# Will this change to a Trainium2 kernel pass its check?

The kernel runs 3 model parts in a row (gpt2xl, stablelm, starcoder3) on the 8 cores of one Trainium2 chip. It is written with Tile and Bass and kept as a source tree under src/, which a build step joins into one file. The check builds it, runs it in the instruction-level simulator with the race detector on, and compares the outputs with a reference. The source before the change passes.

## The change

~~~diff
--- a/src/common/down.py
+++ b/src/common/down.py
@@ -2,7 +2,7 @@
 from src.common.context import BF16, F32
 def new_part(cx, width):
     cx.parts += 1
-    return cx.arena.tile("part", [128, width], BF16, cx.parts % 3)
+    return cx.arena.tile("part", [128, width], BF16, cx.parts % 2)
 def partial_rows(cx, part, hid, kt, weights, width, cut):
     for lo in range(0, width, cut):
         acc = cx.arena.bank("acc", [128, cut], F32)
--- a/src/common/stream.py
+++ b/src/common/stream.py
@@ -5,10 +5,11 @@
     def __init__(self, cx):
         self.cx, self.loads = cx, 0
         self.ring = [cx.tc.alloc_semaphore(f"stream{i}") for i in range(RING)]
-    def load(self, tile, pieces, queues=("sync",), after=None):
+    def load(self, tile, pieces, queues=("sync",), after=None, short=False):
         sem = self.ring[self.loads % RING]
         self.loads += 1
-        pieces = [p for piece in pieces for p in short_runs(*piece)]
+        if short:
+            pieces = [p for piece in pieces for p in short_runs(*piece)]
         with self.cx.tc.tile_critical(name=f"load{self.loads}", done={(sem, 16 * len(pieces)): [tile]}):
             if after is not None:
                 self.cx.nc.sync.keepalive_nop([self.cx.nc.sync.lower_ap(after)])
@@ -39,7 +40,7 @@
             pieces = []
             for index, src in sources:
                 pieces += tiled(t[(slice(None), slice(None), *index)], src[128 * lo : min(rows, 128 * hi)], min(rows, 128 * hi) - 128 * lo)
-            cx.stream.load(t, pieces, after=after)
+            cx.stream.load(t, pieces, after=after, short=True)
             self.tiles.append(t)
             self.parts += [t[:, k] for k in range(hi - lo)]
     def __getitem__(self, k):
--- a/src/gpt2xl/config.py
+++ b/src/gpt2xl/config.py
@@ -5,6 +5,7 @@
 LAST_HEAD = 24 * HEAD
 FF_OWN, FF_LOCAL = 768, 256
 TILES = TOKENS // 128
+STEPS = ((0, 1), (2, 3), (4, 5))
 CHUNKS = {"A": (0, 1), "B": (2, 3, 4, 5)}
 EPS = 1e-5
 KT = ktiles(D)
--- a/src/gpt2xl/ln1.py
+++ b/src/gpt2xl/ln1.py
@@ -1,7 +1,6 @@
 from src.common import evac, mm, norms
 from src.common.context import BF16, F32
-from src.gpt2xl.config import CHUNKS, D, EPS, KT, OWN, PIECES, ROW_CHUNKS, TILES, span
-SECOND = (2, 3, 4, 5, "own")
+from src.gpt2xl.config import D, EPS, KT, OWN, PIECES, ROW_CHUNKS, TILES
 def load(cx, st, tiles, queues=("sync",)):
     x = cx.ins["gpt2xl_x"]
     for j in tiles:
@@ -9,7 +8,7 @@
             t = st.x[j] = cx.arena.tile("xo", [96, D], BF16)
             cx.stream.load(t, [(t[OWN * i : OWN * i + OWN], x[cx.own(128 * i, OWN, OWN), :]) for i in range(TILES)], queues)
         else:
-            t = st.x[j] = cx.arena.tile("x", [128, D], BF16, j % 4)
+            t = st.x[j] = cx.arena.tile("x", [128, D], BF16, j)
             cx.stream.load(t, [(t, x[128 * j : 128 * j + 128, :])], queues)
 def start(cx, st):
     st.hT = cx.arena.tile("hT", [128, 13, 768], BF16)
@@ -23,14 +22,14 @@
         n = st.n[j] = cx.arena.tile("no" if j == "own" else "n", list(st.x[j].shape), BF16, 0 if j == "own" else j % 4)
         norms.normalize(cx, n, st.x[j], stats[i], act=i % 2 == 1)
         yield
-def columns(cx, st, name, ring):
+def columns(cx, st, js, ring):
     gain, bias = (lambda k: cx.vec("g_a", k)), (lambda k: cx.vec("b_a", k))
-    if name == "own":
+    if js == "own":
         yield from norms.rows_to_columns(cx, st.hTo, [(st.n["own"], 0)], PIECES, gain, bias, ring)
     else:
-        first, count = span(name)
-        tiles = [(st.n[j], 128 * j - first) for j in CHUNKS[name]]
-        yield from norms.rows_to_columns(cx, st.hT[:, :, first : first + count], tiles, PIECES, gain, bias, ring)
+        first = 128 * js[0]
+        tiles = [(st.n[j], 128 * j - first) for j in js]
+        yield from norms.rows_to_columns(cx, st.hT[:, :, first : first + 128 * len(js)], tiles, PIECES, gain, bias, ring)
 def residual(cx, st):
     st.xbT = cx.arena.tile("xbT", [128, 13, 96], F32)
     for g in (0, 7):
--- a/src/gpt2xl/mlp_down.py
+++ b/src/gpt2xl/mlp_down.py
@@ -17,7 +17,7 @@
     down.sum_in_columns(cx, y, local, boxes, [cx.consts.stack16] * len(js), KT)
     split_rows(lambda a, b, c: nc.vector.tensor_tensor(a, b, c, ALU.add), st.y0T[:, :, own], y, st.xd[:, :, own])
     yield
-    rows = st.rows[name] = cx.arena.tile("y0r", [n, D], BF16, 0 if name == "A" else 1 + js[0] // 2 % 2)
+    rows = st.rows[name] = cx.arena.tile("y0r" if name == "A" else "y0rB", [n, D], BF16, 0 if name == "A" else js[0] // 2 - 1)
     down.columns_to_rows(cx, rows, st.y0T[:, :, own], KT)
     for i, j in enumerate(js):
         box = st.y0[j]
--- a/src/gpt2xl/plan.py
+++ b/src/gpt2xl/plan.py
@@ -5,7 +5,7 @@
 from src.gpt2xl.config import CHUNKS, D, FF_LOCAL, FF_OWN, LAST_HEAD, QKV, own_span, span
 LN2_PHASES = {"A": ("attn", "attn"), "B": ("ob", "mlpA")}
 REGIONS = [
-    Region("x", 3200, "ln1", "qkv", 4), Region("n", 3200, "ln1", "qkv", 4), Region("xo", 3200, "ln1", "qkv"), Region("no", 3200, "ln1", "qkv"),
+    Region("x", 3200, "ln1", "qkv", 6), Region("n", 3200, "ln1", "qkv", 4), Region("xo", 3200, "ln1", "qkv"), Region("no", 3200, "ln1", "qkv"),
     Region("hT", 19968, "ln1", "qkv"), Region("hTo", 2496, "ln1", "qkv"), Region("xbT", 4992, "ln1", "ob"),
     Region("w3", 14976, "ln1", "qkv"), Region("w2", 3328, "ln1", "qkv"), Region("w24", 4992, "ln1", "qkv"), Region("wo", 41600, "ln1", "ob"),
     Region("wup", 19968, "ln1", "mlpB"), Region("wupL", 6656, "ln1", "mlpA"),
@@ -18,15 +18,15 @@
     Region("mask24", 1536, "qkv", "attn"), Region("keys24", 3072, "ln1", "qkv"), Region("tok24", 4, "ln1", "qkv"),
     Region("mixT", 2496, "ln1", "ob"), Region("h2o", 2496, "attn", "mlpA"),
     Region("hidA", 3072, "mlpA", "mlpA"), Region("hidB", 6144, "mlpB", "l3c"), Region("hidL", 384, "attn", "l3c"),
-    Region("part", 4096, "mlpA", "l3c", 3), Region("xd", 4992, "attn", "l3c"),
-    Region("y0T", 2496, "mlpA", "l3c"), Region("y0r", 3200, "mlpA", "l3c", 3),
+    Region("part", 4096, "mlpA", "l3c", 2), Region("xd", 4992, "attn", "l3c"),
+    Region("y0T", 2496, "mlpA", "l3c"), Region("y0r", 3200, "mlpA", "l3c"), Region("y0rB", 3200, "l3b", "l3c", 2),
     Region("bv", 384, "ln1", "qkv"), Region("bkv", 256, "ln1", "qkv"),
     *(Region("ln2" + c + s, n * own_span(c)[1] * 13, *LN2_PHASES[c]) for c in CHUNKS for s, n in (("_x", 4), ("_t", 4), ("_sq", 2))),
     *(Region("ln2" + c + s, 4 * own_span(c)[1], *LN2_PHASES[c]) for c in CHUNKS for s in ("_mean", "_rstd", "_bits")),
 ]
 BOXES = {"kv24": ([96, 8, 128], "ln1", "attn"), "mix": ([128, 8, QKV], "ln1", "ob"), "h2A": ([128, 8, 13, 32], "ln1", "mlpA")}
 MIDDLE_BOXES = {"h2B": ([128, 8, 13, 64], "ob", "mlpB"), **{f"part{j}": ([128, D], "ob", "mlpA") for j in (0, 1)},
-                **{f"y0_{j}": ([128, D], "ob", "l3c") for j in (0, 1)}}
+                "y0_0": ([128, D], "ob", "l3a"), "y0_1": ([128, D], "ob", "l2n")}
 LATE_BOXES = {f"part{j}": ([128, D], "l3a", "l3c") for j in range(2, 6)}
 PUSHES, MIDDLE_PUSHES, LATE_PUSHES = 1 + 6 + 1, 1 + 2 + 2, 8
 def early_vectors(cx):
--- a/src/gpt2xl/qkv.py
+++ b/src/gpt2xl/qkv.py
@@ -1,6 +1,6 @@
 from src.common import evac, mm
 from src.common.context import ALU, BF16, F32
-from src.gpt2xl.config import CHUNKS, KP, QKV, span
+from src.gpt2xl.config import KP, QKV
 def start(cx, st):
     nc = cx.nc
     st.q01, st.q2, *st.k = (cx.arena.tile("qk", [128, 768], BF16, i) for i in range(5))
@@ -15,8 +15,8 @@
     yield
 def scaled(cx, out, in_, bias):
     cx.nc.vector.tensor_scalar(out, in_, bias, 0.125, ALU.add, ALU.mult)
-def chunk(cx, st, name):
-    first, count = span(name)
+def chunk(cx, st, js):
+    first, count = 128 * js[0], 128 * len(js)
     cols, w, v = slice(first, first + count), st.w3, cx.vec
     lhs = {"q01": lambda k: w[k][:, 0, 0:128], "k01": lambda k: w[k][:, 1, 0:128], "q2": lambda k: st.w2[:, k, :]}
     for m, at in lhs.items():
@@ -31,7 +31,7 @@
             scaled(cx, st.q2[0:64, cols], acc[0:64], v("q2")[0:64])
             evac.shift(cx, st.k[2][0:64, cols], acc[64:128], v("q2")[64:128], act=True)
         yield
-    for j in CHUNKS[name]:
+    for j in js:
         acc = cx.arena.bank("acc", [128, QKV], F32)
         mm.accumulate(cx, acc, [(st.hT[:, k, 128 * j : 128 * j + 128], w[k][:, 2, :]) for k, _ in KP])
         cx.nc.vector.tensor_tensor(st.v[:, j, :], acc, st.bv, ALU.add)
--- a/src/schedule.py
+++ b/src/schedule.py
@@ -7,11 +7,11 @@
 from src.common.stream import Stream
 from src.common.weave import by_hand, chain, run as run_stages, weave
 from src.gpt2xl import attention, head24, ln1, ln2, mlp_down, mlp_up, oproj, plan, qkv
-from src.gpt2xl.config import D
+from src.gpt2xl.config import D, STEPS
 from src.stablelm import down as down2, gate_up, norm as norm2, output as output2, plan as plan2
 from src.stablelm.config import D as D2
 from src.starcoder3 import cache, mix, norm as norm3, oproj as oproj3, plan as plan3, qkv as qkv3, scores
-PHASES = ["ln1", "qkv", "attn", "ob", "mlpA", "mlpB", "l2a", "l2b", "l3a", "l3b", "l3c"]
+PHASES = ["ln1", "qkv", "attn", "ob", "mlpA", "mlpB", "l2n", "l2a", "l2b", "l3a", "l3b", "l3c"]
 RINGS = {"acc": [(0, 1), (1, 1)], "tr": [(2, 1)], "mix": [(3, 1)], "wide": [(4, 2), (6, 2)], "half": [(4, 1), (6, 1)],
          "quad": [(4, 1), (5, 1), (6, 1), (7, 1)], "triple": [(4, 3)], "pair": [(0, 2)]}
 BOXES2 = plan2.BOXES | plan3.EARLY_BOXES
@@ -32,13 +32,18 @@
         layers(cx)
 def layers(cx):
     nc = cx.nc
-    st, st2, st3 = SimpleNamespace(x={}, x2={}, hid={}, sums={}, mix={}, rows={}), SimpleNamespace(wgu=[]), SimpleNamespace()
+    st, st2, st3 = SimpleNamespace(x={}, x2={}, hid={}, sums={}, mix={}, rows={}), SimpleNamespace(wgu=[], parts=[]), SimpleNamespace()
     ln1.load(cx, st, (0, 1))
     cx.consts, cx.vec = Consts(cx), Vectors()
     vectors = [cx.vec.load(cx, "vec0", plan.early_vectors(cx), "scalar")]
     plan.small_loads(cx, st)
     plan.qkv_loads(cx, st)
-    ln1.load(cx, st, (2, 3))
+    ln1.load(cx, st, (2, 3, 4, 5))
+    ln1.load(cx, st, ("own",), ("scalar",))
+    vectors += [cx.vec.load(cx, f"vec{i + 1}", v(cx), "scalar") for i, v in enumerate((plan.late_vectors, plan2.vectors, plan3.vectors))]
+    plan.last_head_loads(cx, st)
+    plan.o_loads(cx, st)
+    plan.up_loads(cx, st)
     ln1.start(cx, st)
     cx.ex = Exchange(cx)
     cx.ex.open(tiles(cx, plan.BOXES), plan.PUSHES)
@@ -46,25 +51,7 @@
     oproj.start(cx, st)
     head24.start(cx, st)
     with by_hand(cx):
-        run_stages(ln1.statistics(cx, st, (0, 1), 0))
-        cx.vec.turn(cx, vectors[0])
-        ln1.load(cx, st, (4, 5, "own"))
-        plan.last_head_loads(cx, st)
-        vectors += [cx.vec.load(cx, f"vec{i + 1}", v(cx), "sync") for i, v in enumerate((plan.late_vectors, plan2.vectors, plan3.vectors))]
-        plan.o_loads(cx, st)
-        plan.up_loads(cx, st)
-        run_stages(ln1.columns(cx, st, "A", "quad"), qkv.third_head(cx, st))
-        second = ln1.statistics(cx, st, ln1.SECOND, 2)
-        weave(qkv.chunk(cx, st, "A"), second)
-        weave(chain(ln1.columns(cx, st, "B", "acc"), ln1.columns(cx, st, "own", "acc")), attention.tiles(cx, st, (0, 1)))
-        weave(qkv.chunk(cx, st, "B"), chain(head24.project(cx, st), ln1.residual(cx, st)))
-        for v in vectors[1:]:
-            cx.vec.turn(cx, v)
-        plan.down_loads(cx, st)
-        ln2.start(cx, st)
-        mlp_up.start(cx, st)
-        weave(attention.tiles(cx, st, (2, 3, 4, 5)), chain(head24.attend(cx, st), oproj.chunk(cx, st, "A"), ln2.chunk(cx, st, "A")))
-        run_stages(mlp_up.local(cx, st, "A"))
+        first_half(cx, st, st2, st3, vectors)
         gathered = nc.dram_tensor("y0_gathered", [4, 128, D], BF16)
         gathered1 = nc.dram_tensor("y1_gathered", [2, 128, D2], BF16)
         cx.ex.open(tiles(cx, plan.MIDDLE_BOXES), plan.MIDDLE_PUSHES)
@@ -77,22 +64,45 @@
         weave(mlp_up.chunk(cx, st, "B"), mlp_down.finish(cx, st, "A", (0, 1)))
         plan2.gate_up_loads(cx, st2, (2, 3), after=st.y0[1])
         plan2.down_loads(cx, st2)
-        plan3.qkv_loads(cx, st3)
+        plan3.query_loads(cx, st3)
         cx.ex.open(tiles(cx, BOXES2), plan2.PUSHES + plan3.EARLY_PUSHES)
         run_stages(norm2.run(cx, st2, st.y0), gate_up.run(cx, st2))
-        plan3.value_loads(cx, st3)
+        plan3.key_loads(cx, st3)
         qkv3.rotation(cx, st3)
         cache.start(cx, st3)
         run_stages(down2.run(cx, st2, ("spec16", "spec8")))
-        run_stages(cache.run(cx, st3))
+        plan3.value_loads(cx, st3, after=cx.ex.boxes["spec8"])
         plan3.o_loads(cx, st3)
         cx.ex.open(tiles(cx, BOXES3) | {"y0_rest": gathered[:], "y1_gathered": gathered1[:]}, plan.LATE_PUSHES + plan2.LATE_PUSHES + plan3.PUSHES)
-        weave(chain(norm3.run(cx, st3, st.y0[0]), qkv3.run(cx, st3)), mlp_down.tile(cx, st, "B", 2))
-        weave(chain(norm3.residual(cx, st3), scores.queries(cx, st3), scores.new_keys(cx, st3), scores.run(cx, st3)), mlp_down.tile(cx, st, "B", 3))
-        weave(mix.run(cx, st3), chain(mlp_down.finish(cx, st, "B", (2, 3)), mlp_down.tile(cx, st, "B", 4)))
-        weave(chain(mix.columns(cx, st3), oproj3.run(cx, st3)), chain(mlp_down.tile(cx, st, "B", 5), output2.run(cx, st2, st.rows["A"])))
-        run_stages(mlp_down.finish(cx, st, "B", (4, 5)))
+        third_layer(cx, st, st2, st3)
     cx.ex.close()
+def first_half(cx, st, st2, st3, vectors):
+    a, b, c = STEPS
+    run_stages(ln1.statistics(cx, st, a, 0))
+    cx.vec.turn(cx, vectors[0])
+    run_stages(ln1.columns(cx, st, a, "quad"), qkv.third_head(cx, st))
+    weave(qkv.chunk(cx, st, a), ln1.statistics(cx, st, b, 2))
+    run_stages(ln1.columns(cx, st, b, "acc"))
+    weave(qkv.chunk(cx, st, b), (attention.tiles(cx, st, a), 2), ln1.statistics(cx, st, c, 4))
+    run_stages(ln1.columns(cx, st, c, "acc"))
+    weave(qkv.chunk(cx, st, c), (attention.tiles(cx, st, b), 2), ln1.statistics(cx, st, ("own",), 6))
+    plan.down_loads(cx, st)
+    plan3.key_value_loads(cx, st3)
+    for v in vectors[1:]:
+        cx.vec.turn(cx, v)
+    ln2.start(cx, st)
+    mlp_up.start(cx, st)
+    head = chain(ln1.columns(cx, st, "own", "acc"), head24.project(cx, st), ln1.residual(cx, st), head24.attend(cx, st))
+    weave(attention.tiles(cx, st, c), (chain(head, oproj.chunk(cx, st, "A"), ln2.chunk(cx, st, "A")), 2))
+    run_stages(mlp_up.local(cx, st, "A"))
+def third_layer(cx, st, st2, st3):
+    weave(norm3.run(cx, st3, st.y0[0]), cache.run(cx, st3))
+    weave(qkv3.run(cx, st3), mlp_down.tile(cx, st, "B", 2))
+    weave(chain(norm3.residual(cx, st3), scores.queries(cx, st3), scores.new_keys(cx, st3), scores.run(cx, st3)),
+          chain(output2.run(cx, st2, st.rows["A"]), mlp_down.tile(cx, st, "B", 3)))
+    weave(mix.run(cx, st3), chain(mlp_down.finish(cx, st, "B", (2, 3)), mlp_down.tile(cx, st, "B", 4)))
+    weave(chain(mix.columns(cx, st3), oproj3.run(cx, st3)), mlp_down.tile(cx, st, "B", 5))
+    run_stages(mlp_down.finish(cx, st, "B", (4, 5)))
 def tiles(cx, boxes):
     return {n: cx.arena.tile("box_" + n, s, BF16) for n, (s, _, _) in boxes.items()}
 def shape_bytes(shape):
--- a/src/stablelm/config.py
+++ b/src/stablelm/config.py
@@ -11,4 +11,6 @@
     if m < 12:
         return [(128 * m, 128, 0)]
     return [(1536, 64, 0), (0, 64, 64)] if m == 12 else [(128 * m - Y0, 128, 0)]
+GATE, TAIL, UP = 0, FF_OWN, FF_OWN + 64
+WIDTH = UP + FF_OWN
 
--- a/src/stablelm/gate_up.py
+++ b/src/stablelm/gate_up.py
@@ -1,17 +1,19 @@
 from src.common import mm
 from src.common.context import ACT, ALU, BF16, F32
-from src.stablelm.config import FF_OWN, TOKENS
+from src.stablelm.config import FF_OWN, GATE, TAIL, TOKENS, UP
 def run(cx, st):
     nc = cx.nc
     st.hid = cx.arena.tile("hid2", [128, 6, 256], BF16)
     nc.gpsimd.memset(st.hid[:, :, TOKENS:], 0.0)
+    for t in st.parts:
+        nc.vector.tensor_copy(t[:, :, TAIL : TAIL + 64], t[:, :, UP + FF_OWN - 64 :])
     project = lambda out, col: mm.accumulate(cx, out, [(st.wgu[k][:, col : col + 128], st.hT[:, k, :]) for k in range(16)])
     for m in range(6):
         both = m < 5
         acc = cx.arena.bank("acc", [128, 2, TOKENS], F32)
-        project(acc[:, 0], 128 * m)
+        project(acc[:, 0], GATE + 128 * m)
         if both:
-            project(acc[:, 1], FF_OWN + 64 + 128 * m)
+            project(acc[:, 1], UP + 128 * m)
         rows = slice(0, 128 if both else 64)
         up = acc[:, 1] if both else acc[64:128, 0]
         act = cx.arena.tile("silu", [128, TOKENS], F32, m % 2)
--- a/src/stablelm/plan.py
+++ b/src/stablelm/plan.py
@@ -1,33 +1,31 @@
 from src.common.arena import Region
 from src.common.context import BF16
 from src.common.stream import Weights, tiled
-from src.stablelm.config import D, FF_OWN, Y0
+from src.stablelm.config import D, FF_OWN, GATE, UP, WIDTH, Y0
 EIGHT = ("core_a", "core_b", "hbm")
 SHARDS = {"stablelm_w_gate": (None, EIGHT), "stablelm_w_up": (None, EIGHT), "stablelm_w_down": (EIGHT, None)}
 REGIONS = [
-    Region("wgu", 16 * 1408 * 2, "mlpA", "l2a"), Region("wdn2", 6 * D * 2, "mlpA", "l2b"),
-    Region("n2", 3200, "l2a", "l2a", 2), Region("h2T", 16 * 192 * 2, "l2a", "l2a"),
+    Region("wgu", 16 * WIDTH * 2, "mlpA", "l2a"), Region("wdn2", 6 * D * 2, "mlpA", "l2b"),
+    Region("n2", 3200, "l2n", "l2n", 2), Region("h2T", 16 * 192 * 2, "l2n", "l2a"),
     Region("silu", 768, "l2a", "l2a", 2), Region("hid2", 6 * 256 * 2, "l2a", "l2b"),
     Region("y1T", 1024, "l3c", "l3c"), Region("y1r", 4096, "l3c", "l3c"),
 ]
-BOXES = {"d2_0": ([128, D], "l2a", "l3c"), "d2_1": ([128, D], "l2a", "l3c")}
+BOXES = {"d2_0": ([128, D], "l2n", "l3c"), "d2_1": ([128, D], "l2n", "l3c")}
 PUSHES, LATE_PUSHES = 2, 2
 def vectors(cx):
     return [(n + "2", [(0, 0, v[:Y0]), (25, 0, v[Y0 + 384 :]), (26, 0, v[Y0 : Y0 + 384])]) for n in "gb" for v in [cx.ins[f"stablelm_{n}_m"]]]
 def gate_up_loads(cx, st, parts, after=None):
-    ins, half, row_bytes = cx.ins, FF_OWN, 2 * 2 * FF_OWN
-    columns = [("w_gate", 0, half, 0), ("w_up", half - 64, half, half), ("w_up", 0, half - 64, half + 64)]
     for lo, hi in ((4 * p, 4 * p + 4) for p in parts):
-        t = cx.arena.tile("wgu", [128, hi - lo, 2 * half], BF16, at=lo * row_bytes)
+        t = cx.arena.tile("wgu", [128, hi - lo, WIDTH], BF16, at=lo * WIDTH * 2)
         pieces = []
-        for name, a, b, at in columns:
-            w, out = ins["stablelm_" + name], slice(at, at + b - a)
+        for name, at in (("w_gate", GATE), ("w_up", UP)):
+            w, out = cx.ins["stablelm_" + name], slice(at, at + FF_OWN)
             if lo < 12:
-                pieces += tiled(t[:, :, out], w[128 * lo : 128 * hi, a:b], 128 * (hi - lo))
+                pieces += tiled(t[:, :, out], w[128 * lo : 128 * hi], 128 * (hi - lo))
             else:
-                pieces += [(t[0:64, 0, out], w[1536:Y0, a:b]), (t[64:128, 0, out], w[Y0 + 384 :, a:b])]
-                pieces += tiled(t[:, 1:4, out], w[Y0 : Y0 + 384, a:b], 384)
-        cx.stream.load(t, pieces, after=after)
+                pieces += [(t[0:64, 0, out], w[1536:Y0]), (t[64:128, 0, out], w[Y0 + 384 :])] + tiled(t[:, 1:4, out], w[Y0 : Y0 + 384], 384)
+        cx.stream.load(t, pieces, after=after, short=True)
+        st.parts.append(t)
         st.wgu += [t[:, k] for k in range(hi - lo)]
 def down_loads(cx, st):
     st.wdn = Weights(cx, "wdn2", [D], [((), cx.ins["stablelm_w_down"][:, :])], FF_OWN, (3,), pad=False)
--- a/src/starcoder3/cache.py
+++ b/src/starcoder3/cache.py
@@ -1,13 +1,11 @@
 from src.common import evac, mm
 from src.common.context import BF16
-from src.starcoder3.plan import cache_pieces
-from src.starcoder3.config import BLOCKS, HEAD, KEYS, PAIRS, PAST
+from src.starcoder3.config import BLOCKS, KEYS, PAIRS, PAST
 def start(cx, st):
     st.kT = cx.arena.tile("kT3", [128, PAIRS, KEYS], BF16)
 def run(cx, st):
     for i in range(PAIRS):
-        k = cx.arena.tile("kn", [128, BLOCKS, HEAD], BF16, i % 2)
-        cx.stream.load(k, cache_pieces(k, cx.ins["starcoder3_k_past"], i))
+        k = st.kn[i]
         turned = cx.arena.bank("wide", [128, BLOCKS, 128], BF16)
         for b in range(BLOCKS):
             mm.transpose(cx, turned[:, b, :], k[:, b, :])
--- a/src/starcoder3/plan.py
+++ b/src/starcoder3/plan.py
@@ -7,9 +7,9 @@
     "w_q": (None, EIGHT), "b_q": (EIGHT,), "w_k": (None, EIGHT), "b_k": (EIGHT,), "w_v": (None, EIGHT), "b_v": (EIGHT,),
     "k_past": (EIGHT, None, None, None), "v_past": (EIGHT, None, None, None), "w_o": (None, EIGHT), "b_o": (EIGHT,)}.items()}
 REGIONS = [
-    Region("wq3", 24 * OWN_COLS * 2, "l2a", "l3a"), Region("wkv3", 24 * 64 * 2, "l2a", "l3a"), Region("wo3", 24 * OWN_COLS * 2, "l3a", "l3c"),
-    Region("kn", BLOCKS * 128 * 2, "l2b", "l2b", 2), Region("kT3", PAIRS * KEYS * 2, "l2b", "l3b"), Region("v3", BLOCKS * 128 * 2, "l2b", "l3c", PAIRS),
-    Region("rot", 256, "l2b", "l3b"), Region("sgn", 4, "l2b", "l2b"), Region("bo3", OWN_COLS * 2, "l2b", "l3b"),
+    Region("wq3", 24 * OWN_COLS * 2, "l2a", "l3a"), Region("wkv3", 24 * 64 * 2, "attn", "l3a"), Region("wo3", 24 * OWN_COLS * 2, "l3a", "l3c"),
+    Region("kn", BLOCKS * 128 * 2, "l2b", "l3a", 6), Region("kT3", PAIRS * KEYS * 2, "l2b", "l3b"), Region("v3", BLOCKS * 128 * 2, "l2b", "l3c", PAIRS),
+    Region("rot", 256, "l2b", "l3b"), Region("sgn", 4, "l2b", "l3a"), Region("bo3", OWN_COLS * 2, "l2b", "l3b"),
     Region("x3T", 768, "l3a", "l3b"), Region("h3T", 1152, "l3a", "l3a"), Region("x3r", D * 2, "l3b", "l3b"), Region("x3o", OWN_COLS * 4, "l3b", "l3c"),
     *(Region("ln3" + n, size, "l3a", "l3a") for n, size in (("_c", 1536), ("_sq", 768), ("_t", 1536), ("_mean", 96), ("_rstd", 96), ("_bits", 96))),
     Region("q3T", 3 * TOKENS * 2, "l3a", "l3a"), Region("kv3T", TOKENS * 2, "l3a", "l3a"), Region("q3r", 448 * 2, "l3a", "l3b"),
@@ -17,7 +17,7 @@
     Region("p3", KEYS * 2, "l3b", "l3c", 2), Region("pt3", BLOCKS * 128 * 2, "l3c", "l3c", 2), Region("ptl", 256, "l3c", "l3c", 2),
     Region("mix3", 144, "l3c", "l3c"), Region("mix3r", OWN_COLS * 2, "l3c", "l3c"), Region("m3T", 24 * TOKENS * 2, "l3c", "l3c"), Region("y2o", OWN_COLS * 2, "l3c", "l3c"),
 ]
-EARLY_BOXES = {"spec16": ([128, Y1], "l2a", "l3a"), "spec8": ([64, Y1], "l2a", "l3a")}
+EARLY_BOXES = {"spec16": ([128, Y1], "l2n", "l3a"), "spec8": ([64, Y1], "l2n", "l3a")}
 BOXES = {"q3": ([24, OWN_COLS], "l3a", "l3b"), "kv3": ([1, 3, 2, 8, 32], "l3a", "l3c"), "m3": ([24, 8, OWN_COLS], "l3a", "l3c"),
          "y2": ([24, 8, OWN_COLS], "l3a", "l3c")}
 EARLY_PUSHES, PUSHES = 2, 2 + 1 + 1
@@ -25,17 +25,22 @@
     v = {k[11:]: a for k, a in cx.ins.items() if k.startswith("starcoder3_")}
     return [("g3", [(0, 0, v["g_a"])]), ("b3", [(0, 0, v["b_a"])]), ("bq3", [(0, 0, v["b_q"])]), ("bkv3", [(0, 0, v["b_k"]), (0, 32, v["b_v"])]),
             *((n, [(0, 0, v[n][0]), (1, 0, v[n][0])]) for n in ("cos", "sin"))]
-def qkv_loads(cx, st):
+def query_loads(cx, st):
+    st.wq = Weights(cx, "wq3", [OWN_COLS], [((), cx.ins["starcoder3_w_q"][:, :])], D, (12,))
+def key_value_loads(cx, st):
     ins = cx.ins
-    st.wq = Weights(cx, "wq3", [OWN_COLS], [((), ins["starcoder3_w_q"][:, :])], D, (12,))
     st.wkv = Weights(cx, "wkv3", [2, 32], [((i,), ins["starcoder3_" + n][:, :]) for i, n in enumerate(("w_k", "w_v"))], D)
 def cache_pieces(dst, cache, i):
     src = cache[i // 2, i % 2].rearrange("(p b) e -> p b e", b=BLOCKS)
     return [(dst[:, a:b], src[:, a:b]) for a, b in ((0, 4), (4, 8), (8, 11))]
-def value_loads(cx, st):
+def key_loads(cx, st):
+    st.kn = [cx.arena.tile("kn", [128, BLOCKS, HEAD], BF16, i) for i in range(PAIRS)]
+    for i, k in enumerate(st.kn):
+        cx.stream.load(k, cache_pieces(k, cx.ins["starcoder3_k_past"], i))
+def value_loads(cx, st, after):
     st.v = [cx.arena.tile("v3", [128, BLOCKS, HEAD], BF16, i) for i in range(PAIRS)]
     for i in range(PAIRS):
-        cx.stream.load(st.v[i], cache_pieces(st.v[i], cx.ins["starcoder3_v_past"], i))
+        cx.stream.load(st.v[i], cache_pieces(st.v[i], cx.ins["starcoder3_v_past"], i), after=after if i == 0 else None)
     st.bo = cx.arena.tile("bo3", [TOKENS, OWN_COLS], BF16)
     cx.stream.load(st.bo, [(st.bo, cx.ins["starcoder3_b_o"][:].partition_broadcast(TOKENS))])
 def o_loads(cx, st):
~~~

## Review

The memory placement comes first. How does the arena place regions?

~~~text
$ cat -n src/common/arena.py | sed -n '1,67p'
1	import random
2	from dataclasses import dataclass
3	PARTITION_BYTES = 212_480
4	BANK_BYTES = 2048
5	@dataclass(frozen=True)
6	class Region:
7	    name: str
8	    bytes: int
9	    first: str
10	    last: str
11	    slots: int = 1
12	    @property
13	    def span(self):
14	        return -(-self.bytes // 32) * 32 * self.slots
15	def place(regions, live, rank):
16	    placed, offsets, top = [], {}, 0
17	    for r in sorted(regions, key=rank):
18	        a, b = live[r.name]
19	        at = 0
20	        for lo, hi, first, last in placed:
21	            if first <= b and a <= last and lo < at + r.span:
22	                at = max(at, hi)
23	        offsets[r.name] = at
24	        top = max(top, at + r.span)
25	        placed.append((at, at + r.span, a, b))
26	        placed.sort()
27	    return offsets, top
28	def fit(regions, phases, tries=400):
29	    live = {r.name: (phases.index(r.first), phases.index(r.last)) for r in regions}
30	    best = None
31	    for seed in range(tries):
32	        shake = random.Random(seed)
33	        weight = {r.name: r.span * (1 + (seed > 0) * shake.uniform(-0.6, 0.6)) for r in regions}
34	        offsets, top = place(regions, live, lambda r: (-weight[r.name], r.name))
35	        if best is None or top < best[1]:
36	            best = offsets, top
37	        if top <= PARTITION_BYTES:
38	            return best
39	    raise AssertionError(f"SBUF plan needs {best[1]} bytes per partition")
40	class Arena:
41	    def __init__(self, tc, stack, regions, phases, rings):
42	        self.regions = {r.name: r for r in regions}
43	        self.offsets, self.top = fit(regions, phases)
44	        self.sbuf = stack.enter_context(tc.sbuf_pool(name="arena", bufs=1))
45	        self.psum = stack.enter_context(tc.psum_pool(name="banks", bufs=1))
46	        self.rings, self.turn, self.made = rings, dict.fromkeys(rings, 0), 0
47	    def tile(self, name, shape, dtype, slot=0, at=0):
48	        r = self.regions[name]
49	        size = dtype_bytes(dtype)
50	        for n in shape[1:]:
51	            size *= n
52	        assert at + size <= r.bytes and slot < r.slots, (name, shape, at + size, r.bytes)
53	        self.made += 1
54	        where = self.offsets[name] + slot * (r.span // r.slots) + at
55	        return self.sbuf.tile(list(shape), dtype, offset=where, name=f"{name}_{self.made}", tag=f"{name}_{self.made}")
56	    def bank(self, ring, shape, dtype):
57	        runs = self.rings[ring]
58	        first, count = runs[self.turn[ring] % len(runs)]
59	        self.turn[ring] += 1
60	        size = dtype_bytes(dtype)
61	        for n in shape[1:]:
62	            size *= n
63	        assert size <= count * BANK_BYTES, (ring, shape)
64	        self.made += 1
65	        return self.psum.tile(list(shape), dtype, offset=first * BANK_BYTES, name=f"{ring}_{self.made}", tag=f"{ring}_{self.made}")
66	def dtype_bytes(dtype):
67	    return 4 if "32" in str(dtype) else 2
~~~

Lines 15 to 39 place regions by phase intervals. The weave helper is wanted as well, since by_hand decides the order of engines. Which lines stand in weave.py, and how do chain, weave with a pair, and by_hand behave?

~~~text
$ grep -rnE . src/common/weave.py
1:from concourse import mybir
2:ORDERED = {mybir.EngineType.PE, mybir.EngineType.Activation, mybir.EngineType.DVE}
3:def by_hand(cx):
4:    return cx.tc.manual_schedule(engines=ORDERED)
5:def chain(*stages):
6:    for s in stages:
7:        yield from s
8:def run(*stages):
9:    for s in stages:
10:        for _ in s:
11:            pass
12:def weave(*stages):
13:    live = [s if isinstance(s, tuple) else (s, 1) for s in stages]
14:    while live:
15:        for s in list(live):
16:            for _ in range(s[1]):
17:                if next(s[0], live) is live:
18:                    live.remove(s)
19:                    break
~~~

arena.py lines 53 to 55 give each tile a fixed offset with its own tag. What do the docs say about tiles at a fixed offset that overlap, and about release of a tile?

~~~text
$ grep -rnE 'offset=|overlap|released?\b' docs
(library or docs, not printed)
~~~

The doc page 02-tile.md covers offset tiles. What does it say of a use of a tile after an overlapping one was made or written?

~~~text
$ cat -n docs/trainium-docs/programming-models/02-tile.md | sed -n '24,100p'
(library or docs, not printed)
~~~

By 02-tile.md line 48, the first write to a tile is held back until every tile written before it on the same bytes has been used for the last time, so a wrong interval can close a cycle rather than corrupt data. The changed order runs output2 beside scores while y1T and y1r start at l3c. What do the lines of src/stablelm/output.py do?

~~~text
$ grep -rnE . src/stablelm
src/stablelm/down.py:1:from src.common import down
src/stablelm/down.py:2:from src.common.context import BF16
src/stablelm/down.py:3:from src.stablelm.config import D, DOWN_CUT, KT_HID
src/stablelm/down.py:4:def run(cx, st, boxes):
src/stablelm/down.py:5:    for j in (0, 1):
src/stablelm/down.py:6:        part = down.new_part(cx, D)
src/stablelm/down.py:7:        yield from down.partial_rows(cx, part, lambda k, r: st.hid[:r, k, 128 * j : 128 * j + 128], KT_HID, st.wdn, D, DOWN_CUT)
src/stablelm/down.py:8:        if j == 0:
src/stablelm/down.py:9:            for name, rows in zip(boxes, (slice(1, 33, 2), slice(33, 49, 2))):
src/stablelm/down.py:10:                cx.ex.gather_rows(cx.ex.boxes[name], part[rows, :])
src/stablelm/down.py:11:        cx.ex.scatter_rows(cx.ex.boxes[f"d2_{j}"], part)
src/stablelm/norm.py:1:from src.common import norms
src/stablelm/norm.py:2:from src.common.context import BF16
src/stablelm/norm.py:3:from src.stablelm.config import EPS, PIECES, REPEATS, ROW_CHUNKS, TOKENS, Y0
src/stablelm/norm.py:4:def run(cx, st, y0):
src/stablelm/norm.py:5:    tiles = []
src/stablelm/norm.py:6:    x = [y0[0], y0[1][:64]]
src/stablelm/norm.py:7:    stats = yield from norms.row_stats(cx, x, ROW_CHUNKS, EPS, 0)
src/stablelm/norm.py:8:    for j, s in enumerate(stats):
src/stablelm/norm.py:9:        n = cx.arena.tile("n2", [x[j].shape[0], Y0], BF16, j)
src/stablelm/norm.py:10:        norms.normalize(cx, n, x[j], s, act=j == 1)
src/stablelm/norm.py:11:        tiles.append((n, 128 * j))
src/stablelm/norm.py:12:    yield
src/stablelm/norm.py:13:    st.hT = cx.arena.tile("h2T", [128, 16, TOKENS], BF16)
src/stablelm/norm.py:14:    yield from norms.rows_to_columns(cx, st.hT, tiles, PIECES, lambda k: cx.vec("g2", k), lambda k: cx.vec("b2", k), "quad", REPEATS)
src/stablelm/config.py:1:from src.common.context import ktiles
src/stablelm/config.py:2:TOKENS, D, FF_OWN, EPS = 192, 2048, 704, 1e-6
src/stablelm/config.py:3:Y0 = 1600
src/stablelm/config.py:4:ROW_CHUNKS = [(400 * i, 400 * i + 400) for i in range(4)] + [(0, D - Y0)]
src/stablelm/config.py:5:PIECES = [[(128 * k, 128, 0)] for k in range(12)] + [[(1536, 64, 0), (384, 64, 64)]] + [[]] * 3
src/stablelm/config.py:6:REPEATS = [(0, 13), (1, 14), (2, 15)]
src/stablelm/config.py:7:KT_HID = ktiles(FF_OWN)
src/stablelm/config.py:8:COLUMNS = ktiles(D)
src/stablelm/config.py:9:DOWN_CUT = 512
src/stablelm/config.py:10:def y0_columns(m):
src/stablelm/config.py:11:    if m < 12:
src/stablelm/config.py:12:        return [(128 * m, 128, 0)]
src/stablelm/config.py:13:    return [(1536, 64, 0), (0, 64, 64)] if m == 12 else [(128 * m - Y0, 128, 0)]
src/stablelm/output.py:1:from src.common import down, evac
src/stablelm/output.py:2:from src.common.context import BF16, F32
(111 lines in all)
~~~

The scores side of that weave is needed too. Which tiles ending at l3b does src/starcoder3/scores.py still read late?

~~~text
$ grep -rnE . src/starcoder3/scores.py
1:from src.common import evac, mm, softmax
2:from src.common.context import BF16, F32
3:from src.starcoder3.config import HEAD, KEYS, PAIRS, PAST, ROUNDS, SCALE
4:def queries(cx, st):
5:    turned = cx.arena.bank("tr", [128, 3, 24], BF16)
6:    for h in range(3):
7:        mm.transpose(cx, turned[:, h], cx.ex.boxes["q3"][:, HEAD * h : HEAD * h + HEAD])
8:    st.qp = cx.arena.tile("qp", [128, PAIRS, 32], BF16)
9:    cx.nc.gpsimd.memset(st.qp, 0.0)
10:    for h in range(3):
11:        out = st.qp[:, :, 4 * h : 4 * h + 4].rearrange("e (t v) r -> e v r t", v=2)
12:        evac.copy(cx, out, turned[:, h].rearrange("e (v r t) -> e v r t", v=2, r=4))
13:    yield
14:def new_keys(cx, st):
15:    kv, one = cx.ex.boxes["kv3"], cx.consts.ones[0:1, 0:1]
16:    acc = cx.arena.bank("tr", [128, PAIRS], F32)
17:    for i in range(PAIRS):
18:        row = kv[:, i // 2, 0, 4 * (i % 2) : 4 * (i % 2) + 4, :].rearrange("u r c -> u (r c)")
19:        cx.nc.tensor.matmul(acc[:, i : i + 1], row, one, start=True, stop=True)
20:    keys = cx.arena.tile("kn3", [128, PAIRS], BF16)
21:    evac.copy(cx, keys, acc)
22:    acc = cx.arena.bank("tr", [128, PAIRS], F32)
23:    cx.nc.tensor.matmul(acc, st.rot, keys, start=True, stop=True)
24:    evac.copy(cx, st.kT[:, :, PAST], acc)
25:    yield
26:def run(cx, st):
27:    st.p = []
28:    for n, pairs in enumerate(ROUNDS):
29:        rows = 32 * len(pairs)
30:        s = cx.arena.bank("triple", [128, KEYS], F32)
31:        for at, i in enumerate(pairs):
32:            for lo in range(0, KEYS, 512):
33:                hi = min(KEYS, lo + 512)
34:                cx.nc.tensor.matmul(s[32 * at : 32 * at + 32, lo:hi], st.qp[:, i], st.kT[:, i, lo:hi], start=True, stop=True)
35:        p = cx.arena.tile("p3", [rows, KEYS], BF16, n)
36:        low, sums = (cx.arena.tile("small", [rows, 1], F32, 2 * n + q) for q in (0, 1))
37:        softmax.exponentials(cx, p, sums, s[:rows], SCALE, low)
38:        cx.nc.vector.reciprocal(sums, sums)
39:        cx.nc.vector.tensor_scalar_mul(p, p, sums)
40:        st.p.append(p)
(41 lines in all)
~~~

The residual of norm3 runs in the same weave, and y0_0 now ends at l3a. Which stage reads y0 in src/starcoder3/norm.py?

~~~text
$ grep -rnE . src/starcoder3/norm.py
1:from src.common import down, evac, mm, norms
2:from src.common.context import ALU, BF16, F32
3:from src.stablelm.config import COLUMNS, y0_columns
4:from src.starcoder3.config import D, EPS, KT, OWN_COLS, TOKENS, Y1
5:def run(cx, st, y0):
6:    nc, c = cx.nc, cx.consts
7:    x = cx.arena.bank("acc", [128, 16, TOKENS], F32)
8:    residual = lambda m: [(y0[0:48, col : col + n], c.ident[0:48, 1:48:2], slice(base, base + n)) for col, n, base in y0_columns(m)]
9:    boxes = [(cx.ex.boxes["spec16"], 0), (cx.ex.boxes["spec8"], 16)]
10:    down.sum_in_columns(cx, x, residual, boxes, [c.stack16, c.stack8], COLUMNS)
11:    st.x = cx.arena.tile("x3T", [128, 16, TOKENS], BF16)
12:    evac.copy(cx, st.x, x, act=False)
13:    yield
14:    st.h = cx.arena.tile("h3T", [128, 24, TOKENS], BF16)
15:    work = cx.arena.tile("ln3_c", [128, 16, TOKENS], F32)
16:    yield from norms.columns(cx, st.h, st.x, work, KT, D, EPS, cx.vec("g3", 0, 24), cx.vec("b3", 0, 24), "ln3")
17:def residual(cx, st):
18:    nc = cx.nc
19:    turned = cx.arena.bank("wide", [TOKENS, Y1], BF16)
20:    for m, col, n in COLUMNS:
21:        mm.transpose(cx, turned[:, col : col + n], st.x[:, m, :])
22:    rows = cx.arena.tile("x3r", [TOKENS, D], BF16)
23:    evac.copy(cx, rows[:, :Y1], turned)
24:    evac.copy(cx, rows[:, Y1:], turned[:, : D - Y1])
25:    st.xo = cx.arena.tile("x3o", [TOKENS, OWN_COLS], F32)
26:    nc.vector.tensor_tensor(st.xo, rows[:, cx.own(0, OWN_COLS, OWN_COLS)], st.bo, ALU.add)
27:    yield
~~~

The part ring drops to two slots. How do the partial_rows and sum_in_columns functions of src/common/down.py use engines and parts?

~~~text
$ grep -rnE . src/common/down.py
1:from src.common import evac, mm
2:from src.common.context import BF16, F32
3:def new_part(cx, width):
4:    cx.parts += 1
5:    return cx.arena.tile("part", [128, width], BF16, cx.parts % 3)
6:def partial_rows(cx, part, hid, kt, weights, width, cut):
7:    for lo in range(0, width, cut):
8:        acc = cx.arena.bank("acc", [128, cut], F32)
9:        mm.accumulate(cx, acc, [(hid(k, r), weights[k][:r, lo : lo + cut]) for k, _, r in kt])
10:        evac.copy(cx, part[:, lo : lo + cut], acc)
11:        yield
12:def sum_in_columns(cx, out, first, boxes, stacks, columns):
13:    nc = cx.nc
14:    for m, col, n in columns:
15:        for i, (lhsT, rhs, rows) in enumerate(first(m)):
16:            nc.tensor.matmul(out[rows, m, :], lhsT, rhs, start=i == 0 or rows.start > 0, stop=True, skip_group_check=True)
17:        for i, ((box, at), stack) in enumerate(zip(boxes, stacks)):
18:            cols = slice(at, at + stack.shape[1])
19:            nc.tensor.matmul(out[:n, m, cols], box[:, col : col + n], stack, start=False, stop=True, skip_group_check=True)
20:def columns_to_rows(cx, out, x, columns):
21:    n = x.shape[2]
22:    turned = cx.arena.bank("wide", [n, out.shape[1]], BF16)
23:    for m, col, rows in columns:
24:        mm.transpose(cx, turned[:, col : col + rows], x[:rows, m, :])
25:    half = out.shape[1] // 2
26:    evac.copy(cx, out[:, :half], turned[:, :half], act=True)
27:    evac.copy(cx, out[:, half:], turned[:, half:], act=False)
~~~

norm.py of starcoder3 shows y0 read in run, before residual, so y0_0 ends in the l3a weave. The lines of output.py beyond line 2 were cut off. Which regions does output2.run use?

~~~text
$ cat -n src/stablelm/output.py | sed -n '1,20p'
1	from src.common import down, evac
2	from src.common.context import BF16, F32
3	from src.stablelm.config import COLUMNS, D, TOKENS, y0_columns
4	def run(cx, st, y0_rows):
5	    ident = cx.consts.ident
6	    y = cx.arena.bank("acc", [128, 16, 32], F32)
7	    residual = lambda m: [(y0_rows[:, c : c + n], ident[:32, :32], slice(base, base + n)) for c, n, base in y0_columns(m)]
8	    boxes = [(cx.ex.boxes[f"d2_{j}"], 16 * j) for j in (0, 1)]
9	    down.sum_in_columns(cx, y, residual, boxes, [cx.consts.stack16] * 2, COLUMNS)
10	    y1T = cx.arena.tile("y1T", [128, 16, 32], BF16)
11	    evac.copy(cx, y1T, y)
12	    yield
13	    rows = cx.arena.tile("y1r", [32, D], BF16)
14	    down.columns_to_rows(cx, rows, y1T, COLUMNS)
15	    for j in (0, 1):
16	        box = cx.ex.boxes["y1_gathered"][j]
17	        cx.ex.gather_rows(box, rows[16 * j : 16 * j + 16])
18	        n = min(128, TOKENS - 128 * j)
19	        cx.nc.sync.dma_start(cx.outs[1][128 * j : 128 * j + n, :], box[:n])
20	    yield
~~~

output.py lines 11 and 14 write y1T and y1r, whose regions start at l3c, now in the weave with scores. Which values of KEYS and PAIRS size kT3, against which y1r at l3c may be placed?

~~~text
$ grep -rnE . src/starcoder3/config.py
1:TOKENS, D, OWN_COLS, Y1 = 24, 3072, 384, 2048
2:SEQS, PAST, HEAD, GROUP = 3, 1408, 128, 12
3:KEYS = PAST + 1
4:BLOCKS = PAST // 128
5:PAIRS = 2 * SEQS
6:EPS, SCALE = 1e-5, 0.088388348
7:KT = [(k % 16, 128) for k in range(24)]
8:ROUNDS = ((0, 1, 2, 3), (4, 5))
~~~

y1r is written by evac.copy in columns_to_rows, and scores.new_keys writes kT3 by evac.copy afterwards. On which engines does src/common/evac.py place copy with act true, false and by default?

~~~text
$ grep -rnE . src/common/evac.py
1:from src.common.context import ACT, ALU
2:def pick(cx, share=2):
3:    cx.turn += 1
4:    return cx.turn % share == 0
5:def copy(cx, out, in_, act=None):
6:    if pick(cx) if act is None else act:
7:        cx.nc.scalar.activation(out, in_, ACT.Copy)
8:    else:
9:        cx.nc.vector.tensor_copy(out, in_)
10:def affine(cx, out, in_, scale, bias, act=None):
11:    if pick(cx) if act is None else act:
12:        cx.nc.scalar.activation(out, in_, ACT.Identity, bias=bias, scale=scale)
13:    else:
14:        cx.nc.vector.tensor_scalar(out, in_, scale, bias, ALU.mult, ALU.add)
15:def shift(cx, out, in_, bias, act=None):
16:    if pick(cx) if act is None else act:
17:        cx.nc.scalar.activation(out, in_, ACT.Identity, bias=bias, scale=1.0)
18:    else:
19:        cx.nc.vector.tensor_scalar(out, in_, bias, None, ALU.add)
~~~

config.py gives PAIRS 6 and KEYS 1409, so kT3 spans 16928 bytes; evac.py lines 5 to 9 use the scalar or vector engine, both in ORDERED of weave.py. Does the check report a cycle between the writes of y1T or y1r and the later scores reads of kT3?

## Verdict

1. The change moves output2.run from the last weave to the weave with norm3.residual, scores.queries, new_keys and scores.run, where kT3 (last l3b) is live. Regions y1T and y1r still start at l3c.
2. Before, output2 wrote them after the scores had finished. Now arena.place may put them on bytes of kT3. With the plain size order (seed 0), wo3 takes 0 to 18432, kT3 18432 to 35360, pt3 (l3c) 18432 to 24064, so y1r likely starts at 24064, inside kT3. Whether a later seed is used was not computed.
3. Tile makes y1r's first write wait for kT3's last use (02-tile.md line 48). In the woven order that write, on scalar and vector, stands before the kT3 column copy of new_keys and before the softmax of scores.run. Manual order keeps them there, so the matmuls cannot finish: a cycle.
4. y0_0 is last read in norm3.run, y0_1 in norm2.run: closed. The n slots of tiles 4 and 5 follow the columns of 0 and 1: closed. Two part slots only add waits, but the wait on the push was not opened: open.
5. Step 3 weighs most: deadlock at the build.

Forecast: deadlock.

## The check

~~~text
tile_stack_gpt2xl_stablelm_starcoder3.py: 37 modules, 1243 lines
E   concourse.bass_interp.DeadlockException: Deadlock detected!
E   Tile y1T_419_3299 (needed by I-3300, InstActivation from src/common/evac.py:7) is waiting for a slot of tag 'y1T_419' (without tag= or offset=, a tile's tag is its name) of pool 'arena' (bufs=1); live tiles on the bytes of that tag's free slots: kT3_359_2726.
E   If tiles on the same bytes must be live at the same time, give one of them other bytes, for example with offset= or a larger ring window.
Core 0 deadlocked waiting for tile slot y1T_419_3299 (space=SB, bytes=131072, tag=Some("y1T_419_arena_102")) in I-3300
(cores stuck: [0]; every core's waits and its program are in check.log)
1 failed
~~~

## Finding the cause

The verdict of a deadlock held: the check names y1T_419, needed by the activation at src/common/evac.py line 7, waiting for the bytes of kT3_359. Does a start of l3b for both output regions remove the cycle, and does a further fault appear behind it?

The message says that tile y1T_419, needed by the activation I-3300 of src/common/evac.py line 7, waits for bytes on which kT3_359 is live. The change moved output2.run from the last weave to the weave with norm3.residual, scores.queries, scores.new_keys and scores.run. Region kT3 lasts until l3b, but the change left y1T and y1r of src/stablelm/plan.py at l3c to l3c, so arena.place may lay them over kT3. output2.run writes y1T in its first stage, before new_keys writes the new column of kT3 and scores.run reads it. The scalar and vector engines keep that order under manual_schedule. The write of y1T waits for the last use of kT3, which stands behind it in the order: a cycle.

~~~diff
--- a/src/stablelm/plan.py
+++ b/src/stablelm/plan.py
@@ -8,7 +8,7 @@
     Region("wgu", 16 * WIDTH * 2, "mlpA", "l2a"), Region("wdn2", 6 * D * 2, "mlpA", "l2b"),
     Region("n2", 3200, "l2n", "l2n", 2), Region("h2T", 16 * 192 * 2, "l2n", "l2a"),
     Region("silu", 768, "l2a", "l2a", 2), Region("hid2", 6 * 256 * 2, "l2a", "l2b"),
-    Region("y1T", 1024, "l3c", "l3c"), Region("y1r", 4096, "l3c", "l3c"),
+    Region("y1T", 1024, "l3b", "l3c"), Region("y1r", 4096, "l3b", "l3c"),
 ]
 BOXES = {"d2_0": ([128, D], "l2n", "l3c"), "d2_1": ([128, D], "l2n", "l3c")}
 PUSHES, LATE_PUSHES = 2, 2
~~~

The build likely passes the scheduler, since y1T and y1r no longer share bytes with kT3 or with other tiles that live through l3b. The run on 8 cores likely matches the reference. The remaining risk is another region whose interval is too short for the new order, such as w24 or hTo.

~~~text
tile_stack_gpt2xl_stablelm_starcoder3.py: 37 modules, 1243 lines
E   concourse.bass_interp.DeadlockException: Deadlock detected!
E   Tile kn_351_2677 (needed by I-4006, InstRemoteWaitInc from src/common/stream.py:13) is waiting for a slot of tag 'kn_351' (without tag= or offset=, a tile's tag is its name) of pool 'arena' (bufs=1); live tiles on the bytes of that tag's free slots: wgu_274_1868.
E   Tile kn_352_2678 (needed by I-4011, InstRemoteWaitInc from src/common/stream.py:13) is waiting for a slot of tag 'kn_352' (without tag= or offset=, a tile's tag is its name) of pool 'arena' (bufs=1); live tiles on the bytes of that tag's free slots: wgu_274_1868.
E   Tile kn_353_2679 (needed by I-4016, InstRemoteWaitInc from src/common/stream.py:13) is waiting for a slot of tag 'kn_353' (without tag= or offset=, a tile's tag is its name) of pool 'arena' (bufs=1); live tiles on the bytes of that tag's free slots: wgu_274_1868.
E   Tile kn_354_2680 (needed by I-4021, InstRemoteWaitInc from src/common/stream.py:13) is waiting for a slot of tag 'kn_354' (without tag= or offset=, a tile's tag is its name) of pool 'arena' (bufs=1); live tiles on the bytes of that tag's free slots: wgu_274_1868.
E   Tile kn_355_2681 (needed by I-4026, InstRemoteWaitInc from src/common/stream.py:13) is waiting for a slot of tag 'kn_355' (without tag= or offset=, a tile's tag is its name) of pool 'arena' (bufs=1); live tiles on the bytes of that tag's free slots: wgu_274_1868, wgu_275_1876.
E   Tile kn_356_2682 (needed by I-4031, InstRemoteWaitInc from src/common/stream.py:13) is waiting for a slot of tag 'kn_356' (without tag= or offset=, a tile's tag is its name) of pool 'arena' (bufs=1); live tiles on the bytes of that tag's free slots: wgu_275_1876.
E   Tile v3_370_2801 (needed by I-4036, InstRemoteWaitInc from src/common/stream.py:13) is waiting for a slot of tag 'v3_370' (without tag= or offset=, a tile's tag is its name) of pool 'arena' (bufs=1); live tiles on the bytes of that tag's free slots: box_y0_1_270_1677.
E   Tile v3_371_2802 (needed by I-4041, InstRemoteWaitInc from src/common/stream.py:13) is waiting for a slot of tag 'v3_371' (without tag= or offset=, a tile's tag is its name) of pool 'arena' (bufs=1); live tiles on the bytes of that tag's free slots: box_y0_1_270_1677.
E   Tile wo3_377_2849 (needed by I-4071, InstRemoteWaitInc from src/common/stream.py:13) is waiting for a slot of tag 'wo3_377' (without tag= or offset=, a tile's tag is its name) of pool 'arena' (bufs=1); live tiles on the bytes of that tag's free slots: wgu_275_1876, wgu_315_2317.
E   Tile wo3_378_2854 (needed by I-4076, InstRemoteWaitInc from src/common/stream.py:13) is waiting for a slot of tag 'wo3_378' (without tag= or offset=, a tile's tag is its name) of pool 'arena' (bufs=1); live tiles on the bytes of that tag's free slots: wgu_315_2317.
E   Tile n2_331_2417 (needed by I-2418, InstTensorScalarPtr from src/common/norms.py:40) is waiting for a slot of tag 'n2_331' (without tag= or offset=, a tile's tag is its name) of pool 'arena' (bufs=1); live tiles on the bytes of that tag's free slots: wq3_319_2369.
E   If tiles on the same bytes must be live at the same time, give one of them other bytes, for example with offset= or a larger ring window.
Core 0 deadlocked waiting for tile slot kn_351_2677 (space=SB, bytes=360448, tag=Some("kn_351_arena_102")) in I-4006
Core 0 deadlocked waiting for tile slot kn_352_2678 (space=SB, bytes=360448, tag=Some("kn_352_arena_102")) in I-4011
Core 0 deadlocked waiting for tile slot kn_353_2679 (space=SB, bytes=360448, tag=Some("kn_353_arena_102")) in I-4016
Core 0 deadlocked waiting for tile slot kn_354_2680 (space=SB, bytes=360448, tag=Some("kn_354_arena_102")) in I-4021
Core 0 deadlocked waiting for tile slot kn_355_2681 (space=SB, bytes=360448, tag=Some("kn_355_arena_102")) in I-4026
Core 0 deadlocked waiting for tile slot kn_356_2682 (space=SB, bytes=360448, tag=Some("kn_356_arena_102")) in I-4031
Core 0 deadlocked waiting for tile slot v3_370_2801 (space=SB, bytes=360448, tag=Some("v3_370_arena_102")) in I-4036
Core 0 deadlocked waiting for tile slot v3_371_2802 (space=SB, bytes=360448, tag=Some("v3_371_arena_102")) in I-4041
Core 0 deadlocked waiting for tile slot wo3_377_2849 (space=SB, bytes=1179648, tag=Some("wo3_377_arena_102")) in I-4071
Core 0 deadlocked waiting for tile slot wo3_378_2854 (space=SB, bytes=1179648, tag=Some("wo3_378_arena_102")) in I-4076
Core 0 deadlocked waiting for tile slot n2_331_2417 (space=SB, bytes=409600, tag=Some("n2_331_arena_102")) in I-2418
(cores stuck: [0]; every core's waits and its program are in check.log)
1 failed
~~~

The y1T cycle is gone, and a second fault appears behind it: n2_331, first written at src/common/norms.py line 40, waits for the bytes of wq3_319. Does a start of l2n for region wq3 cure it, or does another region prove too short?

The message names n2_331, needed by I-2418 of src/common/norms.py line 40, waiting for bytes on which wq3_319 is live; the waits of kn, v3 and wo3 on wgu and box_y0_1 likely follow from it, as norm2 and gate_up cannot run. The change split phase l2n off in front of l2a and moved n2 (src/stablelm/plan.py) to l2n only, but left wq3 of src/starcoder3/plan.py at l2a to l3a. In src/schedule.py plan3.query_loads fills wq3 before norm2.run writes n2, and qkv3.run uses wq3 in the third layer. The arena thus sees l2n and l2a to l3a as disjoint and may lay both on the same bytes. The write of n2 waits for the last use of wq3, which needs the results of norm2: a cycle.

~~~diff
--- a/src/starcoder3/plan.py
+++ b/src/starcoder3/plan.py
@@ -7,7 +7,7 @@
     "w_q": (None, EIGHT), "b_q": (EIGHT,), "w_k": (None, EIGHT), "b_k": (EIGHT,), "w_v": (None, EIGHT), "b_v": (EIGHT,),
     "k_past": (EIGHT, None, None, None), "v_past": (EIGHT, None, None, None), "w_o": (None, EIGHT), "b_o": (EIGHT,)}.items()}
 REGIONS = [
-    Region("wq3", 24 * OWN_COLS * 2, "l2a", "l3a"), Region("wkv3", 24 * 64 * 2, "attn", "l3a"), Region("wo3", 24 * OWN_COLS * 2, "l3a", "l3c"),
+    Region("wq3", 24 * OWN_COLS * 2, "l2n", "l3a"), Region("wkv3", 24 * 64 * 2, "attn", "l3a"), Region("wo3", 24 * OWN_COLS * 2, "l3a", "l3c"),
     Region("kn", BLOCKS * 128 * 2, "l2b", "l3a", 6), Region("kT3", PAIRS * KEYS * 2, "l2b", "l3b"), Region("v3", BLOCKS * 128 * 2, "l2b", "l3c", PAIRS),
     Region("rot", 256, "l2b", "l3b"), Region("sgn", 4, "l2b", "l3a"), Region("bo3", OWN_COLS * 2, "l2b", "l3b"),
     Region("x3T", 768, "l3a", "l3b"), Region("h3T", 1152, "l3a", "l3a"), Region("x3r", D * 2, "l3b", "l3b"), Region("x3o", OWN_COLS * 4, "l3b", "l3c"),
~~~

With wq3 live from l2n, n2 and h2T lie on other bytes and the build likely ends without a deadlock. The plan likely still fits into 212480 bytes. The outputs likely match the reference. The regions w24, hTo and xo, which are still read after wdn is made, remain the main doubt.

~~~text
tile_stack_gpt2xl_stablelm_starcoder3.py: 37 modules, 1243 lines
Relative error of output 0 in the simulator: 3.837e-03
Relative error of output 1 in the simulator: 5.463e-03
Relative error of output 2 in the simulator: 6.046e-03
1 passed
~~~

The fix was run again with one part left out at a time (lines of the changed kernel):
- src/stablelm/plan.py:11: needed; without it: E   concourse.bass_interp.DeadlockException: Deadlock detected!
- src/starcoder3/plan.py:10: needed; without it: E   concourse.bass_interp.DeadlockException: Deadlock detected!

## Why

The build deadlocked because two intervals no longer matched the new order. output2.run moved into the weave with scores.run, and its first write to y1T came before the last uses of kT3, yet y1T still began at l3c and kT3 ended at l3b; the first run names y1T_419 waiting on kT3_359. Phase l2n took n2, but wq3, loaded before norm2.run and used in qkv3.run, began at l2a; the second run names n2_331 waiting on wq3_319. Without either interval edit the deadlock returned.

The verdict held, but the first try mended only y1T and y1r and left wq3 disjoint from n2.

In the source before the change and in the passing version, wq3 and n2 share a phase, and y1T shares one with kT3 or is written in a weave after scores.run.

Read before the verdict: src/common/arena.py:1-67, docs/trainium-docs/programming-models/02-tile.md:24-100, src/stablelm/output.py:1-20.
